# Will this change to a Trainium2 kernel pass its check?

The kernel runs 3 model parts in a row (bertl, olmo1, exaone) on the 8 cores of one Trainium2 chip. It is written with Tile and Bass and kept as a source tree under src/, which a build step joins into one file. The check builds it, runs it in the instruction-level simulator with the race detector on, and compares the outputs with a reference. The source before the change passes.

## The change

~~~diff
--- a/src/schedule.py
+++ b/src/schedule.py
@@ -28,6 +28,7 @@
 from src.olmo1.config import SLICES
 STAGES = ["start", "q0", "q1", "a1", "u0", "d0", "u1", "d1", "qa", "qb", "ab", "ga", "da", "gb0", "gb1", "gb2", "gb3", "db", "tail"]
 RINGS = {"mm": [0, 1, 2], "up": [0, 1, 2, 5], "ln": [3, 5], "pv": [5], "sc": [3, 4], "tp": [6, 7], "l3": [5, 6, 7], "sums": [3, 4, 6, 7]}
+WARM = "warm"
 SEMS = 18
 IN_ORDER = {ENG.PE, ENG.Activation, ENG.DVE, ENG.Pool, ENG.SP}
 def plan():
@@ -56,7 +57,12 @@
     yield from e_load.down_weights(cx)
 def run_order(cx, stages):
     for s in stages:
-        lead(cx.loads, s) if isinstance(s, int) else lead(s, 1)
+        if s is WARM:
+            warm(cx, 2, "sc")
+        elif isinstance(s, int):
+            lead(cx.loads, s)
+        else:
+            lead(s, 1)
 def first_layer(cx):
     scalar, vector = cx.nc.scalar.copy, cx.nc.vector.tensor_copy
     act.want(cx, act.EXP)
@@ -93,7 +99,9 @@
     norm0, project1, norm1 = b_oproj.finish(cx, 0), b_oproj.project(cx, 1), b_oproj.finish(cx, 1)
     lead(norm0, 1)
     cx.enter("u0")
-    drain(project1, norm0)
+    drain(project1)
+    warm(cx, 4, "sc")
+    drain(norm0)
     lead(norm1, 1)
     cx.stream.hold(cx.live["b_x1", 0])
     o_load.qkv_weights(cx, "lo")
@@ -105,7 +113,7 @@
     fold = o_load.fold_qkv_weights(cx)
     scalar(cx.new("o_vec")[:], cx.t["o_vec16"][:])
     drain(b_oproj.residual(cx, 0))
-    warm(cx, 4, "sc")
+    warm(cx, 6, "sc")
     up0 = b_ffn.up(cx, 0)
     drain(up0)
     cx.enter("d0")
@@ -146,11 +154,11 @@
     qkv1, norm0 = o_entry.qkv(cx, 1), o_norm.run(cx, 0)
     a123, g0 = o_attention.run(cx, (1, 2, 3)), o_ffn.gate(cx, 0, ["ab", "ga", "ga", "ga"])
     run_order(cx, [qkv1, 1, qkv1, qkv1, 1, qkv1, qkv1, 1, qkv1, qkv1, a123, 1])
-    run_order(cx, [qkv1, norm0, a123, norm0, qkv1, 1, a123, qkv1, qkv1, 1])
+    run_order(cx, [qkv1, norm0, a123, norm0, qkv1, 1, WARM, a123, WARM, qkv1, qkv1, 1])
     drain(norm0, qkv1)
     lead(cx.loads, 2)
     cx.enter("ab")
-    run_order(cx, [a123, a123, 1, a123, 1, a123, 1, g0, a123, a123, g0, a123])
+    run_order(cx, [WARM, a123, WARM, a123, 1, WARM, a123, 1, a123, 1, g0, a123, a123, g0, a123])
     drain(a123)
     run_order(cx, [g0, g0])
     cx.enter("ga")
~~~

## Review

The diff adds calls of warm with the ring name sc and a new WARM entry for run_order. The first question is where warm is defined and which other lines of src/ call it or name the sc ring.

~~~text
$ grep -rnE 'warm\(|import.*warm|"sc"|\bRINGS\b|def lead|def drain' src
src/olmo1/finish.py:15:    nc, bank = cx.nc, cx.bank(("mm", "sc")[j > 1], [P, 512])
src/olmo1/attention.py:10:        live[i, h] = scores = cx.bank("sc", [P, (i + 1) * P])
src/olmo1/entry.py:66:    swapped = cx.bank("sc", [P, width])
src/bertl/attention.py:11:        live[s, h, i] = scores = cx.bank("sc", [P, N])
src/schedule.py:12:from src.common.matmul import warm
src/schedule.py:30:RINGS = {"mm": [0, 1, 2], "up": [0, 1, 2, 5], "ln": [3, 5], "pv": [5], "sc": [3, 4], "tp": [6, 7], "l3": [5, 6, 7], "sums": [3, 4, 6, 7]}
src/schedule.py:37:        cx = Ctx(tc, ins, outs, stack, plan(), STAGES, RINGS)
src/schedule.py:63:    warm(cx, 7)
src/schedule.py:101:    warm(cx, 6, "sc")
src/schedule.py:108:    warm(cx, 4, "sc")
src/schedule.py:142:        warm(cx, 2)
src/common/order.py:4:def drain(*stages):
src/common/order.py:12:def lead(stage, pieces):
src/common/matmul.py:21:def warm(cx, n, role="mm"):
src/exaone/attention.py:10:    banks = [cx.bank("sc", [P, B, HALF, G]) for _ in range(2)]
~~~

The grep placed warm at src/common/matmul.py line 21 and its sc calls at src/schedule.py lines 101 and 108; banks named sc are also taken in the attention files and in src/olmo1/entry.py line 66. What does warm write, and from which tiles does it read?

~~~text
$ cat -n src/common/matmul.py | sed -n '1,60p'
1	from src.common.dims import BF16, P
2	from src.common.order import arrived
3	def accumulate(cx, out, pairs, first=True, last=True, section=False):
4	    end = len(pairs) - 1
5	    for i, (lhsT, rhs) in enumerate(pairs):
6	        cx.last_pe = ins = cx.nc.tensor.matmul(out, lhsT, rhs, start=first and i == 0, stop=last and i == end)
7	        section or arrived(cx, ins)
8	    return ins
9	def side_by_side(cx, role, rows, chunks, banks=1):
10	    stride = 32 if rows <= 32 else 64
11	    outs = []
12	    while len(outs) < chunks:
13	        group = [cx.bank(role, [P, 512]) for _ in range(banks)]
14	        outs += [group[i % banks][at : at + rows, :] for i, at in enumerate(range(0, P, stride))]
15	    return outs[:chunks]
16	def accumulate_chunks(cx, outs, steps):
17	    for i, (lhsT, rhs) in enumerate(steps):
18	        for n, out in enumerate(outs):
19	            cx.last_pe = cx.nc.tensor.matmul(out, lhsT, rhs(n), start=i == 0, stop=i == len(steps) - 1)
20	            arrived(cx, cx.last_pe)
21	def warm(cx, n, role="mm"):
22	    if "warm" not in cx.t:
23	        cx.nc.vector.memset(cx.new("warm")[:], 0.0)
24	    zero, bank = cx.t["warm"], cx.bank(role, [P, 512])
25	    for i in range(n):
26	        cx.nc.tensor.matmul(bank[:], zero[:, :P], zero[:], start=i == 0, stop=i == n - 1)
27	def flip(cx, src, blocks, tokens, evacuate, group=8):
28	    per = min(blocks, 1024 // tokens, group)
29	    view = src.rearrange("t (p k) -> t k p", k=blocks)
30	    for k0 in range(0, blocks, per):
31	        n = min(per, blocks - k0)
32	        bank = cx.bank("tp", [P, per, tokens], dtype=BF16)
33	        for i in range(n):
34	            cx.nc.tensor.transpose(bank[:, i, :], view[:, k0 + i, :], cx.t["ident"][:tokens, :tokens])
35	        evacuate(bank[:, :n, :], k0, n)
~~~

Lines 21-26 show that warm multiplies the tile warm into a fresh bank, and memsets the tile only if cx.t lacks it. Where in src/ are the tile warm's lifetime, its placement and the function bank set?

~~~text
$ grep -rnE '\bwarm\b|def bank|def new|def enter|cx\.banks|\bWARM\b|last_pe' src
src/schedule.py:12:from src.common.matmul import warm
src/schedule.py:63:    warm(cx, 7)
src/schedule.py:101:    warm(cx, 6, "sc")
src/schedule.py:108:    warm(cx, 4, "sc")
src/schedule.py:142:        warm(cx, 2)
src/common/arena.py:57:    def enter(self, stage):
src/common/arena.py:64:    def new(self, name):
src/common/arena.py:72:    def bank(self, role, shape, dtype=F32):
src/common/pipe.py:17:        self.cx.last_pe = section
src/common/stream.py:14:        after, self.held = self.held or self.cx.last_pe, None
src/common/consts.py:15:        bf("warm", (512,), first, last),
src/common/matmul.py:6:        cx.last_pe = ins = cx.nc.tensor.matmul(out, lhsT, rhs, start=first and i == 0, stop=last and i == end)
src/common/matmul.py:19:            cx.last_pe = cx.nc.tensor.matmul(out, lhsT, rhs(n), start=i == 0, stop=i == len(steps) - 1)
src/common/matmul.py:20:            arrived(cx, cx.last_pe)
src/common/matmul.py:21:def warm(cx, n, role="mm"):
src/common/matmul.py:22:    if "warm" not in cx.t:
src/common/matmul.py:23:        cx.nc.vector.memset(cx.new("warm")[:], 0.0)
src/common/matmul.py:24:    zero, bank = cx.t["warm"], cx.bank(role, [P, 512])
src/common/context.py:18:        self.stream, self.pipe, self.last_pe = Stream(self), Pipe(self), None
src/common/context.py:19:    def new(self, name):
src/common/context.py:22:    def bank(self, role, shape, **kw):
src/common/context.py:24:    def enter(self, stage):
src/exaone/sums.py:21:            cx.last_pe = nc.tensor.matmul(out, lhsT, rhs[:, at], start=k == 0, stop=k == len(pairs) - 1)
~~~

The grep placed warm's size at src/common/consts.py line 15, with bounds first and last, and bank, new and enter in src/common/arena.py. How does the arena choose a bank of a ring?

~~~text
$ cat -n src/common/arena.py | sed -n '1,80p'
1	from dataclasses import dataclass
2	from src.common.dims import BF16, F32, P
3	SBUF_BYTES = 212480
4	BANK_BYTES = 2048
5	ALIGN = 64
6	POWERS = (0.25, 0.5, 0.75, 1, 1.25, 1.5, 2, 3)
7	@dataclass
8	class Buf:
9	    name: str
10	    free: tuple
11	    dtype: object
12	    first: str
13	    last: str
14	    parts: int = P
15	    offset: int = -1
16	    @property
17	    def nbytes(self):
18	        n = 4 if self.dtype == F32 else 2
19	        for d in self.free:
20	            n *= d
21	        return -(-n // ALIGN) * ALIGN
22	def pack(bufs, stages):
23	    at = {s: i for i, s in enumerate(stages)}
24	    life = lambda b: at[b.last] - at[b.first] + 1
25	    full = [sum(b.nbytes for b in bufs if at[b.first] <= i <= at[b.last]) for i in range(len(stages))]
26	    peak = lambda b: max(full[at[b.first] : at[b.last] + 1])
27	    keys = [lambda b, p=p, q=q: -(b.nbytes**p) * life(b) ** q for p in POWERS for q in (0, *POWERS)]
28	    keys += [lambda b: (-peak(b), -b.nbytes), lambda b: (-peak(b), -life(b), -b.nbytes)]
29	    tries = [fit(sorted(bufs, key=key), at) for key in keys]
30	    top, offsets = min(tries, key=lambda x: x[0])
31	    for b in bufs:
32	        b.offset = offsets[b.name]
33	    return top
34	def fit(order, at):
35	    placed, offsets = [], {}
36	    for b in order:
37	        lo, hi = at[b.first], at[b.last]
38	        assert lo <= hi, b.name
39	        pos = 0
40	        for start, end in sorted((s, e) for s, e, first, last in placed if first <= hi and lo <= last):
41	            if pos + b.nbytes <= start:
42	                break
43	            pos = max(pos, end)
44	        offsets[b.name] = pos
45	        placed.append((pos, pos + b.nbytes, lo, hi))
46	    return max(end for _, end, _, _ in placed), offsets
47	class Arena:
48	    def __init__(self, tc, stack, bufs, stages, rings):
49	        self.plan = {b.name: b for b in bufs}
50	        assert len(self.plan) == len(bufs), "two buffers of one name"
51	        used = pack(bufs, stages)
52	        assert used <= SBUF_BYTES, f"the plan needs {used} bytes a partition"
53	        self.sbuf = stack.enter_context(tc.sbuf_pool(name="arena", bufs=1))
54	        self.psum = stack.enter_context(tc.psum_pool(name="banks", bufs=1))
55	        self.rings, self.turn, self.count = rings, dict.fromkeys(rings, 0), 0
56	        self.stages, self.stage = stages, 0
57	    def enter(self, stage):
58	        assert self.stages.index(stage) >= self.stage, stage
59	        self.stage = self.stages.index(stage)
60	    def alive(self, name):
61	        b = self.plan[name]
62	        assert self.stages.index(b.first) <= self.stage <= self.stages.index(b.last), (name, self.stages[self.stage])
63	        return b
64	    def new(self, name):
65	        b = self.alive(name)
66	        return self.sbuf.tile([b.parts, *b.free], b.dtype, offset=b.offset, name=name)
67	    def slot(self, name):
68	        turn = self.turn.setdefault(name, 0)
69	        self.turn[name] += 1
70	        count = sum(n.rpartition(".")[0] == name for n in self.plan)
71	        return self.new(f"{name}.{turn % count}")
72	    def bank(self, role, shape, dtype=F32):
73	        ring = self.rings[role]
74	        at = ring[self.turn[role] % len(ring)]
75	        self.turn[role] += 1
76	        self.count += 1
77	        size = 4 if dtype == F32 else 2
78	        for d in shape[1:]:
79	            size *= d
80	        assert size <= BANK_BYTES, shape
~~~

Line 15 of src/common/consts.py gives warm the bounds first and last, whose values are not shown there, and run_order takes the stages of the diff. Which stage names does src/schedule.py pass, and in which order do the stages run around the changed calls?

~~~text
$ cat -n src/schedule.py | sed -n '28,107p'
28	from src.olmo1.config import SLICES
29	STAGES = ["start", "q0", "q1", "a1", "u0", "d0", "u1", "d1", "qa", "qb", "ab", "ga", "da", "gb0", "gb1", "gb2", "gb3", "db", "tail"]
30	RINGS = {"mm": [0, 1, 2], "up": [0, 1, 2, 5], "ln": [3, 5], "pv": [5], "sc": [3, 4], "tp": [6, 7], "l3": [5, 6, 7], "sums": [3, 4, 6, 7]}
31	SEMS = 18
32	IN_ORDER = {ENG.PE, ENG.Activation, ENG.DVE, ENG.Pool, ENG.SP}
33	def plan():
34	    return inbox.plan("start", "tail") + consts.plan("start", "tail") + b_plan.buffers() + o_plan.buffers() + e_plan.buffers()
35	def run(tc, ins, outs):
36	    with ExitStack() as stack:
37	        cx = Ctx(tc, ins, outs, stack, plan(), STAGES, RINGS)
38	        cx.y0 = [tc.nc.dram_tensor(f"y0_{s}", [CORES, 48, 1024], BF16) for s in range(2)]
39	        cx.y1 = tc.nc.dram_tensor("y1_0", [CORES, 16, 2048], BF16)
40	        drams = [d[:, :, :] for d in [*cx.y0, cx.y1]]
41	        stack.enter_context(exchange.opened(cx, inbox.SIZES, drams, SEMS))
42	        stack.enter_context(tc.manual_schedule(engines=IN_ORDER))
43	        both_last(cx, second_layer(cx, first_layer(cx)))
44	def loads(cx):
45	    yield from o_load.tables(cx)
46	    yield from e_load.past(cx, "k")
47	    yield from o_load.o_weights(cx)
48	    for s in range(SLICES):
49	        yield from o_load.gate_weights(cx, s)
50	    yield from o_load.down_weights(cx)
51	    yield from e_load.qkv_weights(cx)
52	    yield from e_load.past(cx, "v")
53	    yield from e_load.o_weights(cx)
54	    for n in ("gate", "up"):
55	        yield from e_load.gate_weights(cx, n)
56	    yield from e_load.down_weights(cx)
57	def run_order(cx, stages):
58	    for s in stages:
59	        lead(cx.loads, s) if isinstance(s, int) else lead(s, 1)
60	def first_layer(cx):
61	    scalar, vector = cx.nc.scalar.copy, cx.nc.vector.tensor_copy
62	    act.want(cx, act.EXP)
63	    warm(cx, 7)
64	    consts.build(cx)
65	    cx.loads = loads(cx)
66	    b_load.first(cx)
67	    b_load.o_weights(cx)
68	    b_load.up_weights(cx)
69	    o_load.vectors(cx, cx.nc.sync)
70	    e_load.vectors(cx, cx.nc.sync)
71	    b_wdown = b_load.down_weights(cx)
72	    lead(b_wdown, 1)
73	    cx.core = cx.nc.gpsimd.partition_id()
74	    b_load.residuals(cx, 0)
75	    b_load.residuals(cx, 1)
76	    consts.build_mine(cx)
77	    o_load.constants(cx)
78	    cx.enter("q0")
79	    qkv0 = b_qkv.run(cx, 0)
80	    lead(qkv0, 3)
81	    b_load.vectors(cx, "qvec", vector)
82	    drain(qkv0)
83	    cx.enter("q1")
84	    mixes, qkv1 = b_attention.run(cx), b_qkv.run(cx, 1)
85	    for pieces in (2, 1, 1, 2, 1, 1):
86	        lead(mixes, 1)
87	        lead(qkv1, pieces)
88	    drain(qkv1, mixes)
89	    cx.stream.hold(cx.live["b_mix", 1])
90	    drain(b_wdown)
91	    b_load.vectors(cx, "fvec", scalar)
92	    drain(b_oproj.project(cx, 0))
93	    norm0, project1, norm1 = b_oproj.finish(cx, 0), b_oproj.project(cx, 1), b_oproj.finish(cx, 1)
94	    lead(norm0, 1)
95	    cx.enter("u0")
96	    drain(project1, norm0)
97	    lead(norm1, 1)
98	    cx.stream.hold(cx.live["b_x1", 0])
99	    o_load.qkv_weights(cx, "lo")
100	    o_load.qkv_weights(cx, "hi")
101	    warm(cx, 6, "sc")
102	    drain(norm1)
103	    e_load.tables(cx)
104	    e_load.constants(cx)
105	    fold = o_load.fold_qkv_weights(cx)
106	    scalar(cx.new("o_vec")[:], cx.t["o_vec16"][:])
107	    drain(b_oproj.residual(cx, 0))
~~~

The hunks in src/schedule.py split a drain, add two warm calls, raise another from 4 to 6 and put WARM entries into two run_order lists. Which stages stand between lines 108 and 187, and between which generators' pieces does a WARM entry fall?

~~~text
$ cat -n src/schedule.py | sed -n '108,187p'
108	    warm(cx, 4, "sc")
109	    up0 = b_ffn.up(cx, 0)
110	    drain(up0)
111	    cx.enter("d0")
112	    down0 = b_ffn.down(cx, 0, ("dve", "act"))
113	    cx.stream.hold(cx.live["b_x1", 1])
114	    lead(cx.loads, 6)
115	    drain(b_oproj.residual(cx, 1), down0, some(fold, 3))
116	    cx.enter("u1")
117	    up1 = b_ffn.up(cx, 1)
118	    run_order(cx, [up1, up1, fold, up1, fold, up1, fold])
119	    drain(up1)
120	    act.want(cx, act.EXP)
121	    return fold
122	def second_layer(cx, fold):
123	    f0, n0 = b_finish.run(cx, 0), o_entry.norm(cx, 0)
124	    cx.enter("d1")
125	    d1 = b_ffn.down(cx, 1, ("act", "act"))
126	    cx.stream.hold(cx.live["b_sums", 0])
127	    run_order(cx, [f0, 4, d1, f0, d1, d1, n0])
128	    keys = e_keys.turn(cx, "ddaaaaaa")
129	    drain(d1, n0, fold, o_load.turn_tables(cx))
130	    lead(keys, 2)
131	    cx.stream.hold(cx.live["o_n", 0])
132	    lead(cx.loads, 4)
133	    cx.enter("qa")
134	    qkv0 = o_entry.qkv(cx, 0)
135	    f1, n1 = b_finish.run(cx, 1), o_entry.norm(cx, 1)
136	    run_order(cx, [f1, f1, *[qkv0] * 3, keys, *[qkv0] * 3, keys, n1, *[qkv0] * 3, keys, *[qkv0] * 3, keys])
137	    drain(n1, qkv0, keys)
138	    cx.enter("qb")
139	    a0 = o_attention.run(cx, (0,))
140	    for _ in range(4):
141	        lead(a0, 1)
142	        warm(cx, 2)
143	    drain(a0)
144	    cx.stream.hold(cx.live["o_n", 1])
145	    lead(cx.loads, 2)
146	    qkv1, norm0 = o_entry.qkv(cx, 1), o_norm.run(cx, 0)
147	    a123, g0 = o_attention.run(cx, (1, 2, 3)), o_ffn.gate(cx, 0, ["ab", "ga", "ga", "ga"])
148	    run_order(cx, [qkv1, 1, qkv1, qkv1, 1, qkv1, qkv1, 1, qkv1, qkv1, a123, 1])
149	    run_order(cx, [qkv1, norm0, a123, norm0, qkv1, 1, a123, qkv1, qkv1, 1])
150	    drain(norm0, qkv1)
151	    lead(cx.loads, 2)
152	    cx.enter("ab")
153	    run_order(cx, [a123, a123, 1, a123, 1, a123, 1, g0, a123, a123, g0, a123])
154	    drain(a123)
155	    run_order(cx, [g0, g0])
156	    cx.enter("ga")
157	    n1 = o_norm.run(cx, 1)
158	    run_order(cx, [g0, 1, g0] * 4 + [n1, n1, g0, n1])
159	    drain(g0)
160	    return n1
161	def both_last(cx, n1):
162	    cx.enter("da")
163	    drain(n1, o_ffn.down(cx, 0))
164	    b_finish.output(cx)
165	    weave(second_group(cx), third_layer(cx))
166	    end = e_ffn.finish(cx)
167	    lead(end, 2)
168	    drain(o_finish.run(cx, 3))
169	    o_finish.send(cx, 2, 3)
170	    drain(end)
171	    for j in (2, 3):
172	        o_finish.store(cx, j)
173	def second_group(cx):
174	    slots = ["gb0", "gb1", "gb2", "gb3"]
175	    gate, y1 = o_ffn.gate(cx, 1, slots), o_finish.run(cx, 0)
176	    more = {"gb0": (2, 0, 0, 0), "gb1": (2, 2, 1, 1), "gb2": (1, 1, 1, 1), "gb3": (2, 2, 1, 1)}
177	    for slot in slots:
178	        cx.enter(slot)
179	        if slot == "gb0":
180	            cx.stream.hold(cx.live["o_h", 1])
181	        if slot == "gb3":
182	            o_finish.rows(cx)
183	        for n in more[slot]:
184	            run_order(cx, [n, gate, gate] if slot == "gb0" else [n, gate])
185	            if slot == "gb1":
186	                lead(y1, 1)
187	            yield
~~~

Lines 148-149 show qkv1 and norm0 interleaved with a123, the diff puts WARM entries among them, and arena lines 72-75 rotate sc blindly over banks 3 and 4. Which sc banks does the generator behind qkv1 in src/olmo1/entry.py hold across its pieces?

~~~text
$ cat -n src/olmo1/entry.py | sed -n '1,78p'
1	from src.common.dims import ALU, CORES, OWN, P
2	from src.common.matmul import accumulate, flip
3	from src.common.norms import Layer
4	from src.common.softmax import turn
5	from src.olmo1.config import E, EPS, GROUPS, HEADS, KHALF, SCALE, own, span
6	from src.olmo1.plan import NORMED, NORMED_PARTS, ROWS, normed_block, normed_in
7	def norm(cx, g):
8	    nc, x = cx.nc, cx.t[f"b_y0.{g}"]
9	    norm = Layer(cx, f"o_n1.{g}")
10	    for i in range(2):
11	        norm.feed(x[:, i * 512 : (i + 1) * 512])
12	    norm.close(EPS)
13	    n, nT = cx.new(f"o_n.{g}"), cx.new(f"o_nT.{g}")
14	    norm.norm(n[:], x[:])
15	    yield
16	    per, batches = KHALF // NORMED_PARTS[g], []
17	    def out(bank, k0, c):
18	        nc.vector.tensor_copy(nT[:, k0 : k0 + c, :], bank[:, :, ROWS - own(g) :])
19	        batches.append((normed_in(cx, g, k0 // per), nT[:, k0 : k0 + c, :]))
20	    flip(cx, n, KHALF, ROWS, out, group=per)
21	    cx.live["o_n", g] = cx.ex.spread(*batches) if g else cx.ex.gather(*batches[0], "R p k t -> S p R k t")
22	    yield
23	def by_sender(ap):
24	    return ap.rearrange("p (j r i) -> p r j i", r=CORES, i=OWN)
25	def gathered(ap):
26	    return ap.rearrange("p (r j i) -> p r j i", r=CORES, i=OWN)
27	def qkv(cx, g):
28	    nc, t, at = cx.nc, cx.t, span(g)
29	    if g == 0:
30	        for n in ("o_qT", "o_kT", "o_v"):
31	            cx.new(n)
32	    width = at.stop - at.start
33	    late = []
34	    for h in range(HEADS):
35	        banks = [cx.bank("mm", [P, width]) for _ in "qkv"]
36	        for half in range(2):
37	            for part, (n, scale) in enumerate((("o_qT", SCALE), ("o_kT", 1.0), ("o_v", 1.0))):
38	                cols = slice((part * HEADS + h) * E, (part * HEADS + h + 1) * E)
39	                blocks = range(half * KHALF // 2, (half + 1) * KHALF // 2)
40	                pairs = [(t["o_wqkv"][:, k, cols], normed_block(cx, g, k)) for k in blocks]
41	                if half:
42	                    raw = cx.arena.slot("o_raw")
43	                    evacuate = lambda bank: nc.scalar.mul(by_sender(raw[:, :width]), gathered(bank), scale)
44	                    operands = [t["o_wqkv"], t[NORMED[g]]]
45	                    cx.pipe.run("qkv", "act", banks[part], pairs, evacuate, operands, [raw], first=False)
46	                    late.append((n, raw[:, :width], h))
47	                else:
48	                    accumulate(cx, banks[part][:], pairs, last=False)
49	                yield
50	                if len(late) > (2, 1)[g] or late and not half:
51	                    place(cx, g, *late.pop(0))
52	    for one in late:
53	        place(cx, g, *one)
54	    yield
55	def place(cx, g, n, raw, h):
56	    t, at = cx.t, span(g)
57	    if n == "o_v":
58	        tiles = slice(GROUPS[g][0], GROUPS[g][-1] + 1)
59	        turn(cx, raw, t[n][:, tiles, h * E : (h + 1) * E], len(GROUPS[g]), cx.nc.scalar.copy)
60	    else:
61	        rotate(cx, raw, t[n][:, h, at], at)
62	def rotate(cx, raw, dst, at):
63	    v, t = cx.nc.vector, cx.t
64	    width = at.stop - at.start
65	    turned, scaled = (cx.arena.slot(n)[:, :width] for n in ("o_turn", "o_scaled"))
66	    swapped = cx.bank("sc", [P, width])
67	    cx.nc.tensor.matmul(swapped[:], t["o_swap"][:], raw, start=True, stop=True)
68	    v.tensor_tensor(scaled, raw, t["o_cos"][:, at], ALU.mult)
69	    v.tensor_tensor(turned, swapped[:], t["o_sin"][:, at], ALU.mult)
70	    v.tensor_tensor(dst, scaled, turned, ALU.add)
~~~

The first grep placed a bank of sc at src/olmo1/attention.py line 10, whose scores stay in a live table. In which piece of a123 is each scores bank taken, written and last read, with respect to the WARM entries around the a123 pieces?

~~~text
$ cat -n src/olmo1/attention.py | sed -n '1,70p'
1	from src.common import softmax
2	from src.common.dims import P
3	from src.common.matmul import accumulate
4	from src.common.order import pipeline
5	from src.olmo1.config import E, HEADS
6	from src.olmo1.plan import part_in
7	def run(cx, tiles):
8	    nc, t, live, sums = cx.nc, cx.t, {}, cx.ex.set()
9	    def score(i, h):
10	        live[i, h] = scores = cx.bank("sc", [P, (i + 1) * P])
11	        at = slice(i * P, (i + 1) * P)
12	        nc.tensor.matmul(scores[:], t["o_qT"][:, h, at], t["o_kT"][:, h, : at.stop], start=True, stop=False)
13	        nc.tensor.matmul(scores[:, at], t["ident"][:], t["o_mask"][:], start=False, stop=True)
14	    def exp(i, h):
15	        raw, col = cx.arena.slot("o_raw_p"), cx.arena.slot("o_col")
16	        softmax.exp(cx, live[i, h][:], raw[:, : (i + 1) * P], col)
17	        live[i, h] = raw, col
18	    def divide(i, h):
19	        prob, (raw, col) = cx.arena.slot("o_p"), live[i, h]
20	        softmax.divide(cx, prob[:, : (i + 1) * P], raw[:, : (i + 1) * P], col)
21	        live[i, h] = prob
22	    def turn(i, h):
23	        probT = cx.arena.slot("o_pT")
24	        softmax.turn(cx, live[i, h], probT[:, : i + 1, :], i + 1, (nc.vector.tensor_copy, nc.scalar.copy)[h])
25	        live[i, h] = probT
26	    def mixing(i, h):
27	        bank = cx.bank("pv", [P, P])
28	        accumulate(cx, bank[:], [(t["o_v"][:, k, h * E : (h + 1) * E], live[i, h][:, k, :]) for k in range(i + 1)])
29	        if h == 0:
30	            live[i] = cx.arena.slot("o_mix")
31	        nc.vector.tensor_copy(live[i][:, h, :], bank[:])
32	    def output(i, h):
33	        if h == HEADS - 1:
34	            project(cx, i, live[i], sums)
35	            if i == tiles[-1]:
36	                sums.close()
37	    units = [(i, h) for h in range(HEADS) for i in tiles]
38	    yield from pipeline(units, (0, score), (0, exp), (1, divide), (2, turn), (3, mixing), (4, output))
39	def project(cx, j, mix, sums):
40	    for n in range(4):
41	        part = cx.arena.slot("o_part")
42	        at = slice(n * 512, (n + 1) * 512)
43	        weights = [cx.t[f"o_wo.{h}"] for h in range(HEADS)]
44	        pairs = [(mix[:, h, :], w[:, at]) for h, w in enumerate(weights)]
45	        cx.pipe.copy("project", ("act", "dve", "act", "act")[n], cx.bank("mm", [P, 512]), pairs, part[:], [mix, *weights], part)
46	        sums.scatter(part_in(cx, j)[:, at], part[:], "R (S i) n -> S (R i) n")
~~~

Arena lines 72-80 stop before the bank tile is made, so what a second taking of one bank waits for is not shown. What do the rest of bank and the code after it do with the earlier tile of the same bank?

~~~text
$ cat -n src/common/arena.py | sed -n '72,100p'
72	    def bank(self, role, shape, dtype=F32):
73	        ring = self.rings[role]
74	        at = ring[self.turn[role] % len(ring)]
75	        self.turn[role] += 1
76	        self.count += 1
77	        size = 4 if dtype == F32 else 2
78	        for d in shape[1:]:
79	            size *= d
80	        assert size <= BANK_BYTES, shape
81	        return self.psum.tile(shape, dtype, offset=at * BANK_BYTES, name=f"{role}{self.count}")
82	def ring(make, name, slots, *rest):
83	    return [make(f"{name}.{i}", *rest) for i in range(slots)]
84	def bf(name, free, first, last, parts=P):
85	    return Buf(name, free, BF16, first, last, parts)
86	def f32(name, free, first, last, parts=P):
87	    return Buf(name, free, F32, first, last, parts)
~~~

In src/olmo1/attention.py score and exp share a piece (line 38), and rotate in src/olmo1/entry.py takes and reads its bank in one piece. Bank 3 also belongs to ln: which generators take banks?

~~~text
$ grep -rnE 'bank\(|class Layer|def pipeline|def (finish|project|residual|run|exp|turn)\(|side_by_side\(|Layer\(|^HEADS|^[A-Z_, ]*(HEADS|SLICES|SEQS?|UNITS|TILES)[A-Z_, ]* =|units =' src
src/olmo1/norm.py:7:def run(cx, g):
src/olmo1/norm.py:9:    norm, x1 = Layer(cx, f"o_n2.{g}"), cx.new(f"o_x16.{g}")
src/olmo1/norm.py:15:        banks = side_by_side(cx, ("tp", "sums")[g], rows, per, banks=2)
src/olmo1/config.py:3:TILES = T // P
src/olmo1/config.py:5:HEADS = 2
src/olmo1/config.py:13:SLICES = 4
src/olmo1/finish.py:14:def run(cx, j):
src/olmo1/finish.py:15:    nc, bank = cx.nc, cx.bank(("mm", "sc")[j > 1], [P, 512])
src/olmo1/attention.py:7:def run(cx, tiles):
src/olmo1/attention.py:10:        live[i, h] = scores = cx.bank("sc", [P, (i + 1) * P])
src/olmo1/attention.py:14:    def exp(i, h):
src/olmo1/attention.py:22:    def turn(i, h):
src/olmo1/attention.py:27:        bank = cx.bank("pv", [P, P])
src/olmo1/attention.py:37:    units = [(i, h) for h in range(HEADS) for i in tiles]
src/olmo1/attention.py:39:def project(cx, j, mix, sums):
src/olmo1/attention.py:45:        cx.pipe.copy("project", ("act", "dve", "act", "act")[n], cx.bank("mm", [P, 512]), pairs, part[:], [mix, *weights], part)
src/olmo1/ffn.py:22:            bank, sums = cx.bank("mm", [P, at]), []
src/olmo1/ffn.py:52:        cx.pipe.copy("down", ("dve", "act")[n % 2], cx.bank("mm", [P, 512]), pairs, part[:], used, part)
src/olmo1/load.py:21:        src, dst, bank = cx.t["o_turn16"], cx.new(f"o_{n}"), cx.bank("tp", [P, P, TILES])
src/olmo1/entry.py:9:    norm = Layer(cx, f"o_n1.{g}")
src/olmo1/entry.py:35:        banks = [cx.bank("mm", [P, width]) for _ in "qkv"]
src/olmo1/entry.py:66:    swapped = cx.bank("sc", [P, width])
src/bertl/config.py:5:TILES = N // P
src/bertl/finish.py:8:def run(cx, s):
src/bertl/finish.py:10:    norm, banks = Layer(cx, f"b_n2.{s}"), side_by_side(cx, "ln", MINE, 2)
src/bertl/attention.py:7:def run(cx):
src/bertl/attention.py:11:        live[s, h, i] = scores = cx.bank("sc", [P, N])
src/bertl/attention.py:13:    def exp(s, h, i):
src/bertl/attention.py:21:    def turn(s, h, i):
src/bertl/attention.py:28:            live[s] = cx.bank("pv", [P, N])
src/bertl/attention.py:34:    units = [(s, h, i) for s in range(SEGMENTS) for h in range(2) for i in range(TILES)]
src/bertl/ffn.py:9:    banks = [cx.bank("up", [P, 2, HERE]) for _ in range(KF // 2)]
src/bertl/ffn.py:41:        pairs, bank = [(hid[:, f, :P], rows[f][:, at]) for f in range(KF)], cx.bank("mm", [P, HALF])
src/bertl/ffn.py:48:    third, bank = cx.arena.slot("b_last"), cx.bank("mm", [P, HALF])
src/bertl/qkv.py:5:def run(cx, s):
src/bertl/qkv.py:17:        cx.pipe.run("qk", "dve", cx.bank("mm", [P, N]), pairs, evacuate, [t[w], xT], [dst, t["b_qvec"]])
src/bertl/qkv.py:19:    bank = cx.bank("mm", [P, TILES, P])
src/bertl/oproj.py:6:def project(cx, s):
src/bertl/oproj.py:8:    cx.live["b_ln", s] = norm, banks = Layer(cx, f"b_n1.{s}"), side_by_side(cx, "up", MINE, 2, banks=2)
src/bertl/oproj.py:16:def finish(cx, s):
(76 lines in all)
~~~

The listing, cut at 40 lines, showed src/bertl/oproj.py line 8 taking banks from up (0, 1, 2, 5) and src/olmo1/norm.py line 15 from tp (6, 7) for g 0; it did not list order.py. Does norm0 or norm1 at src/bertl/oproj.py line 16 take or share anything when project1 runs first?

~~~text
$ cat -n src/bertl/oproj.py | sed -n '1,50p'
1	from src.bertl.config import EPS, HALF, KD, MINE, PARTS
2	from src.bertl.plan import VEC, mix_in, x1_in
3	from src.common.dims import ACT, ALU, CORES
4	from src.common.matmul import accumulate_chunks, flip, side_by_side
5	from src.common.norms import Layer
6	def project(cx, s):
7	    t, mix = cx.t, mix_in(cx, s)
8	    cx.live["b_ln", s] = norm, banks = Layer(cx, f"b_n1.{s}"), side_by_side(cx, "up", MINE, 2, banks=2)
9	    at = lambda n: slice(n * HALF, (n + 1) * HALF)
10	    steps = [(t["resid"][:], lambda n: t[f"b_xown.{s}"][:, at(n)])]
11	    steps += [(mix[:, r, :], lambda n, r=r: t["b_wo"][:, r, at(n)]) for r in range(CORES)]
12	    accumulate_chunks(cx, banks, steps)
13	    for bank in banks:
14	        norm.feed(bank)
15	    yield
16	def finish(cx, s):
17	    nc, t = cx.nc, cx.t
18	    norm, banks = cx.live.pop(("b_ln", s))
19	    norm.close(EPS)
20	    norm.shift()
21	    normed = cx.new(f"b_n.{s}")
22	    norm.norm(normed[:, :HALF], banks[0])
23	    norm.norm_act(normed[:, HALF:], banks[1])
24	    yield
25	    batches = []
26	    def out(bank, k0, n):
27	        x1 = x1_in(cx, s, k0 // n)
28	        for k in range(k0, k0 + n):
29	            gain, bias = (t["b_fvec"][:, VEC[c] + k : VEC[c] + k + 1] for c in ("g_a", "b_a"))
30	            if k // 2 % 2:
31	                nc.vector.tensor_scalar(x1[:, 0, k - k0, :], bank[:, k - k0, :], gain, bias, ALU.mult, ALU.add)
32	            else:
33	                nc.scalar.activation(x1[:, 0, k - k0, :], bank[:, k - k0, :], ACT.Identity, bias=bias, scale=gain)
34	        batches.append((cx.ex.set(), lambda q: [(x1[:, q], x1[:, 0])] if q else []))
35	    flip(cx, normed, KD, MINE, out, group=KD // PARTS)
36	    cx.ex.mates(*batches)
37	    for sent, _ in batches:
38	        sent.close()
39	    cx.live["b_x1", s] = sent.arrival
40	    yield
41	def residual(cx, s):
42	    v, t, x1 = cx.nc.vector, cx.t, cx.t[f"b_x1.{s}"][:MINE, :]
43	    v.tensor_tensor(x1, t[f"b_n.{s}"][:], t["b_ga"][:], ALU.mult)
44	    v.tensor_tensor(x1, x1, t["b_ba"][:], ALU.add)
45	    yield
~~~

Line 17 of src/common/pipe.py, printed by an earlier grep, sets cx.last_pe, and src/olmo1/entry.py line 45 runs the second half of each accumulation through this pipe. Which semaphores does the pipe count and wait on, and can a warm matmul between two pieces reach them?

~~~text
$ cat -n src/common/pipe.py | sed -n '1,70p'
1	from src.common.matmul import accumulate
2	class Pipe:
3	    def __init__(self, cx):
4	        self.cx, alloc, nc = cx, cx.tc.alloc_semaphore, cx.nc
5	        self.engines = {e: (q, alloc(f"pipe_pe_{e}"), alloc(f"pipe_{e}")) for e, q in (("act", nc.scalar), ("dve", nc.vector))}
6	    def run(self, name, engine, bank, pairs, evacuate, operands, results, **how):
7	        self.sums(name, engine, bank, [(bank[:], pairs, how)], evacuate, operands, results)
8	    def sums(self, name, engine, bank, sums, evacuate, operands, results):
9	        queue, pe, copied = self.engines[engine]
10	        done = {(pe, 1): [t[:] for t in operands], (copied, 1): [t[:] for t in (bank, *results)]}
11	        with self.cx.tc.tile_critical(name=name, done=done) as section:
12	            for out, pairs, how in sums:
13	                last = accumulate(self.cx, out, pairs, section=True, **how)
14	            last.then_inc(pe, 1)
15	            queue.wait_ge(pe, 1)
16	            evacuate(bank).then_inc(copied, 1)
17	        self.cx.last_pe = section
18	    def copy(self, name, engine, bank, pairs, out, operands, result, **how):
19	        copy = self.cx.nc.scalar.copy if engine == "act" else self.cx.nc.vector.tensor_copy
20	        self.run(name, engine, bank, pairs, lambda b: copy(out, b[:]), operands, [result], **how)
~~~

Pipe lines 11-16 make both increments and the wait for the PE inside a critical section. In oproj.py no bank from sc or ln is taken directly; its norm sums lie in up banks 0, 1, 2, 5. Still unread: order.py, norms.py, softmax.py, consts.py line 15 in context, and Tile's release rule. Does the changed kernel pass the check?

## Verdict

1. The change splits project1 from norm0 with warm(4, sc), raises one warm from 4 to 6, and adds five WARM entries of two matmuls in qb and ab.
2. Banks: sc is 3 and 4 (schedule.py 30). project(1) holds two banks of the up ring (oproj.py 8), whose banks are 0, 1, 2, 5, while the added warm at u0 runs. qkv holds three mm banks from one half to the next (entry.py 35-48); an added mm warm could have hit these, but an sc warm does not. o_norm group 0 uses tp, 6 and 7.
3. Former sc tiles: score and exp share pipeline offset 0 (attention.py 38), and rotate takes and reads swapped in one call (entry.py 66-69), so likely none waits for a later piece. Six added takings keep the parity of the two-bank ring after ab; inside, only short tiles move.
4. Order: drain(project1) still comes between the first piece of norm0 (line 94) and the rest of it; norm0's live entry came from project(0); norm1 starts afterwards as before. The order of pieces in norm0 is kept.
5. Semaphores: pipe.py 11-16 keeps its written increments and its wait for the PE within one section; warm adds neither.
6. SBUF: warm is memset once (matmul.py 22-23); its lifetime, likely start to tail, was not read in context and stays open, though small, as does Tile's ordering of bank reuse, on which each bank already relies.
7. The weightiest risk, a deadlock from a bank still held, finds no holder in the lines read.

Forecast: passes.

## The check

~~~text
tile_stack_bertl_olmo1_exaone.py: 41 modules, 1833 lines
Relative error of output 0 in the simulator: 4.140e-03
Relative error of output 1 in the simulator: 7.400e-03
Relative error of output 2 in the simulator: 1.053e-02
1 passed
~~~

## What the pass rests on

The check passed, with relative errors 4.140e-03, 7.400e-03 and 1.053e-02. The sc role matters because qkv holds its mm banks over its two halves (src/olmo1/entry.py 35-48). When a new tile overlaps one that is used again later, does the tile library's text say that the new one waits for a release, or is it let through?

~~~text
$ grep -rnE 'waiting for tile slot|manual_schedule|overlap.*(tile|release)|release.*(overlap|last use|pool)' lib/concourse
(library or docs, not printed)
~~~

The source lines read so far leave the ordering of overlapping tiles open: arena line 81 only passes an offset. What do the docs pages say of a tile placed by offset over a tile whose last access comes later on the same in-order engine?

~~~text
$ grep -rnE 'offset=|[Dd]eadlock|releas' docs
(library or docs, not printed)
~~~

docs/trainium-docs/programming-models/02-tile.md answers it: tiles placed by offset in a pool may overlap, and Tile holds back the first write to such a tile until the last use of each tile written before it on the same bytes (line 48). Of a manual_schedule region, where each listed engine keeps the written order, it says that the compile ends in a deadlock when the slot of a pool required by one instruction is set free only by a later one on the same engine (line 206). Does WARM on mm, while qkv1 holds that ring, meet exactly that?

The role sc in run_order's WARM keeps the warm matmuls off the mm ring. By the first WARM in qb, nine pieces of qkv1 have been traced (seven in schedule.py line 148, two in the next list), so head 1 has taken all three mm banks and left its q, k and v sums open between halves. With mm, the next bank of the ring is the one of the q sum. The warm matmul must then wait for that tile's release, which needs the second-half matmuls of qkv1 standing later on the in-order PE: a cycle.

~~~diff
--- a/src/schedule.py
+++ b/src/schedule.py
@@ -58,7 +58,7 @@
 def run_order(cx, stages):
     for s in stages:
         if s is WARM:
-            warm(cx, 2, "sc")
+            warm(cx, 2)
         elif isinstance(s, int):
             lead(cx.loads, s)
         else:
~~~

Likely a deadlock at the build: Tile's scheduler should report a warm matmul or its mm tile at src/common/matmul.py lines 24-26 waiting for the slot of a bank from src/olmo1/entry.py line 35; the simulator should never start.

~~~text
tile_stack_bertl_olmo1_exaone.py: 41 modules, 1833 lines
E   concourse.bass_interp.DeadlockException: Deadlock detected!
E   Tile mm119_9038 (needed by I-9039, InstMatmult from src/common/matmul.py:26) is waiting for a slot of tag 'offset=0 bytes=2048 bufs=1 align_bytes=32' of pool 'banks' (bufs=1); all of that tag's slots are held by mm111_8961.
E   If the tiles on a line above must be live at the same time, raise bufs= for their tag or give some of them another tag.
E   If tiles on the same bytes must be live at the same time, give one of them other bytes, for example with offset= or a larger ring window.
Core 0 deadlocked waiting for tile slot mm119_9038 (space=PSUM, bytes=262144, tag=Some("offset=0 bytes=2048 bufs=1 align_bytes=32_banks_98")) in I-9039
(cores stuck: [0]; every core's waits and its program are in check.log)
1 failed
~~~

## Why

In run_order (src/schedule.py), WARM calls warm with the role sc, which takes PSUM banks 3 and 4. At the first WARM in qb, qkv1 (src/olmo1/entry.py, lines 35-48) has head 1's three sums open in the mm banks 0, 1 and 2, and their second-half matmuls come later on the in-order PE. With only the role changed to mm, the build stopped in Tile's scheduler: mm119, needed by a warm matmul (src/common/matmul.py line 26), waited for the slot at offset 0 held by mm111, likely head 1's q sum. That run changed all WARM entries together, so it does not isolate their positions. In these runs, warm matmuls between pieces of qkv1 held on sc and deadlocked on mm, while the mm warms at lines 63 and 142 of the source before the change stand where no qkv generator is part-way through.

Read before the verdict: src/common/matmul.py:1-60, src/common/arena.py:1-80, src/schedule.py:28-107, src/schedule.py:108-187, src/olmo1/entry.py:1-78, src/olmo1/attention.py:1-70, src/common/arena.py:72-100, src/bertl/oproj.py:1-50, src/common/pipe.py:1-70.
